# Will this change to a Trainium2 kernel pass its check?

The kernel runs 4 model parts in a row (lintf, samvit, mingru, tinystar) on the 8 cores of one Trainium2 chip. It is written with Tile and Bass and kept as a source tree under src/, which a build step joins into one file. The check builds it, runs it in the instruction-level simulator with the race detector on, and compares the outputs with a reference. The source before the change passes.

## The change

~~~diff
--- a/src/mingru/mlp.py
+++ b/src/mingru/mlp.py
@@ -14,15 +14,15 @@
 def early(p):
     t = p.t
     chain(p, residual(p), [(t("m.order"), t("m.y1")[:, 0:512]), bias_row(p, t("m.rows"), 0, ALL, C.ROWS)], p.bank[RESIDUAL].free, part="first")
-def onto(p, n, mark, bank, free=None):
-    src, dst = p.bank[bank].ap[:, 0 : 4 * C.ROWS].rearrange("p (k r) -> p k r", k=4), p.t("m.yT")[:, n, :, :]
+def onto(p, mark, bank):
+    src, dst = p.bank[bank].ap[:, 0 : 4 * C.ROWS].rearrange("p (k r) -> p k r", k=4), p.t("m.yT")
     m = p.bank[bank].free = p.dve.after(mark).tensor_copy(dst, src)
     outs = [residual(p)[:, j * 128 : j * 128 + 128] for j in range(4)]
-    return add_rows(p, outs, dst, [m, free])
+    return add_rows(p, outs, dst, m)
 def stage(p, trail):
     t, rows = p.t, C.ROWS
     steps = [(r, t("m.gT")[:, r, :]) for r in range(8)]
-    x1 = onto(p, 0, turned_product(p, p.bank[2], t("m.wo"), steps, rows, 4, trail.there), 2)
+    x1 = onto(p, turned_product(p, p.bank[2], t("m.wo"), steps, rows, 4, trail.there), 2)
     spin(p, 1, 6)
     root = t("root")[:, 0:1]
     m = mean_square(p, residual(p), t("m.xn2"), t("root")[:, 1:2], root, C.EPS, x1)
@@ -40,7 +40,7 @@
                 view = lambda bank: bank.ap[:, 0 : 4 * rows].rearrange("p (n r) -> p n r", n=4)
                 g = p.act.after(m).activation(t("m.sg")[:, 4 * c : 4 * c + 4, :], view(p.bank[gb]), FN.Silu)
         hid.append(p.dve.after(m, g).tensor_tensor(t("m.hid")[:, 4 * c : 4 * c + 4, :], view(p.bank[ub]), t("m.sg")[:, 4 * c : 4 * c + 4, :], ALU.mult))
-    steps = [(j, t("m.hid")[:, j, :], hid[j // 4], p.stream.mark("m.down")) for j in range(12)]
-    m = onto(p, 1, turned_product(p, p.bank[0], t("m.down"), steps, rows, 4), 0, xn)
+    steps = [(t("m.hid")[:, j, :], t("m.down")[:, j, :], hid[j // 4], p.stream.mark("m.down")) for j in range(12)]
+    m = chain(p, residual(p), steps, xn, part="next")
     return p.dve.after(m).tensor_copy(t("m.y2"), residual(p))
 
--- a/src/mingru/plan.py
+++ b/src/mingru/plan.py
@@ -43,7 +43,7 @@
         ("m.sg", (128, 12, 40), F32),
         ("m.hid", (128, 12, 40), BF16),
         ("m.y2", (40, 512), BF16),
-        ("m.yT", (128, 2, 4, 40), BF16),
+        ("m.yT", (128, 4, 40), BF16),
     ]),
 ]
 
--- a/src/schedule.py
+++ b/src/schedule.py
@@ -70,10 +70,10 @@
             p.stream.through("m.gate", after=halves.here)
         with p.section("mingru"):
             p.act.engine.preload_act_table(FN.Silu)
-            ahead(p)
             piece = m_windows.stage(p, None)
             pieces = exchange.gather(p, "pieces", t("m.pieces"), t("m.piece").rearrange("p k r -> p (k r)"), piece)
             p.stream.through("m.up", after=pieces.here)
+            ahead(p)
             t_keys.turn(p, range(0, 12), (4, 5, 6, 7), t_keys.double(p))
             warm.spin(p, 1, 7)
             g = m_scan.stage(p, pieces)
~~~

## Review

The diff moves ahead(p) in src/schedule.py from before m_windows.stage to after the stream's m.up request. The schedule around that hunk: what does ahead issue, and what else stands between the old and the new place?

~~~text
$ cat -n src/schedule.py | sed -n '1,80p'
1	from contextlib import ExitStack
2	from src.common import consts, exchange, outputs, slots, warm
3	from src.common.isa import ALU, FN
4	from src.common.program import Program
5	from src.lintf import attend as l_attend
6	from src.lintf import loads as l_loads
7	from src.lintf import mix as l_mix
8	from src.lintf import mlp as l_mlp
9	from src.lintf import plan as l_plan
10	from src.mingru import loads as m_loads
11	from src.mingru import mlp as m_mlp
12	from src.mingru import plan as m_plan
13	from src.mingru import scan as m_scan
14	from src.mingru import windows as m_windows
15	from src.samvit import attend as s_attend
16	from src.samvit import loads as s_loads
17	from src.samvit import mlp as s_mlp
18	from src.samvit import plan as s_plan
19	from src.samvit import scores as s_scores
20	from src.tinystar import attend as t_attend
21	from src.tinystar import keys as t_keys
22	from src.tinystar import loads as t_loads
23	from src.tinystar import mlp as t_mlp
24	from src.tinystar import plan as t_plan
25	from src.tinystar import query as t_query
26	from src.tinystar import total as t_total
27	PLAN = [*consts.PLAN, *slots.PLAN, *l_plan.PLAN, *s_plan.PLAN, *m_plan.PLAN, *t_plan.PLAN]
28	def fill(p, core):
29	    first, second = s_loads.batches(p, core)
30	    m_own, m_late = m_loads.batches(p)
31	    vec, kn, vn, t_first, t_late = t_loads.batches(p, core)
32	    for batches in (first, second, m_own[1:], [kn], m_own[:1], [vec], m_late, t_first, [vn], t_late):
33	        p.stream.add(batches)
34	def ahead(p):
35	    m_scan.ahead(p)
36	    t_query.ahead(p)
37	    p.dve.tensor_scalar(p.t("t.eighth"), p.t("t.rows")[0:2, :], 0.125, None, ALU.mult)
38	def run(tc, ins, outs):
39	    with ExitStack() as stack, tc.manual_schedule():
40	        p = Program(tc, ins, outs, PLAN, stack)
41	        t, nc = p.t, p.nc
42	        p.stream.add(l_loads.batches(p))
43	        side = nc.vector.snap(nc.vector.partition_id() // 4)
44	        p.gathered = slots.gathered(p)
45	        with p.section("lintf"):
46	            p.stream.through("l.rows2")
47	            core = nc.sync.partition_id()
48	            fill(p, core)
49	            consts.make(p)
50	            nc.gpsimd.remote_dma_hostgen_rebase()
51	            k, mine = l_attend.stage(p)
52	            states = exchange.gather(p, "states", t("l.states"), t("l.mine").rearrange("p j f -> p (j f)"), mine)
53	            p.stream.through("s.rows", after=states.here)
54	            y = l_mlp.stage(p, l_mix.stage(p, k, states))
55	            warm.spin(p, 0, 10)
56	            rows = exchange.swap(p, "rows", t("l.pair")[:, 0, :], t("l.pair")[:, 1, :], y)
57	            p.stream.through("s.far", after=rows.here)
58	        with p.section("samvit"):
59	            s_attend.ahead(p)
60	            s_attend.prepare(p)
61	            qk, v = s_attend.stage(p, side)
62	            m_windows.prepare(p)
63	            mT = s_scores.stage(p, qk, v)
64	            heads = exchange.swap(p, "heads", t("s.other"), t("s.mT").rearrange("p j r -> p (j r)"), mT)
65	            p.stream.through("s.down1", after=heads.here)
66	            s_mlp.early(p, mT)
67	            part = s_mlp.stage(p, heads)
68	            exchange.to_first(p, "y0", [(p.gathered["y0"], t("l.pair")[:, 1, :])], None)
69	            halves = exchange.scatter(p, "halves", t("s.halves"), t("s.part"), part, "R (m S j) c -> S (R m j) c", m=4, j=4)
70	            p.stream.through("m.gate", after=halves.here)
71	        with p.section("mingru"):
72	            p.act.engine.preload_act_table(FN.Silu)
73	            ahead(p)
74	            piece = m_windows.stage(p, None)
75	            pieces = exchange.gather(p, "pieces", t("m.pieces"), t("m.piece").rearrange("p k r -> p (k r)"), piece)
76	            p.stream.through("m.up", after=pieces.here)
77	            t_keys.turn(p, range(0, 12), (4, 5, 6, 7), t_keys.double(p))
78	            warm.spin(p, 1, 7)
79	            g = m_scan.stage(p, pieces)
80	            trail = exchange.scatter(p, "trail", t("m.gT"), t("m.g"), g)
~~~

Lines 34-37 show that ahead issues m_scan.ahead, t_query.ahead and a vector write of t.eighth from t.rows; it now follows the gather and the m.up request at lines 75-76. Following m_scan.ahead from line 35: which tiles does it read and write, and does m_scan.stage use them?

~~~text
$ cat -n src/mingru/scan.py | sed -n '1,70p'
1	from src.common.isa import ALU, FN
2	from src.common.mm import chain
3	from src.common.vectors import columns
4	from src.mingru import config as C
5	def ahead(p):
6	    t = p.t
7	    m = columns(p, t("m.cols")[:, 0:2], [(t("m.vec"), [slice(0, 128)])], 2, p.stream.mark("m.vec"), p.act)
8	    p.pool.after(m).tensor_scalar(t("m.cols")[:, 2:3], t("m.cols")[:, 1:2], C.SHIFT, 0.5, ALU.add, ALU.mult)
9	def stage(p, pieces):
10	    t, cols = p.t, p.t("m.cols")
11	    f, u, y = (p.bank[b].ap[:, 0 : C.LENGTH] for b in (4, 5, 6))
12	    x = t("m.pieces").rearrange("p r (k m j) -> p k m r j", k=4, j=4)
13	    over = lambda w: [(w[:, k, :], x[:, k, 0:10, :, :]) for k in range(4)]
14	    mf, mu, my = chain(p, f, over(t("m.wf")), [pieces.there, p.stream.mark("m.wf", "m.wu", "m.wy"), [p.bank[b].free for b in (4, 5, 6)]]), chain(p, u, over(t("m.wu"))), chain(p, y, over(t("m.wy")))
15	    th, keep, feed, trail, side = (t("m." + n) for n in ("th", "keep", "feed", "trail", "side"))
16	    a = p.act.after(mf).activation(th, f, FN.Tanh, bias=cols[:, 2:3], scale=0.5)
17	    k = p.dve.after(a).tensor_scalar(keep, th, 0.5, 0.5, ALU.mult, ALU.add)
18	    b = p.pool.after(a).tensor_scalar(feed, th, -0.5, 0.5, ALU.mult, ALU.add)
19	    d = p.dve.after(mu, b).scalar_tensor_tensor(feed, u, cols[:, 0:1], feed, ALU.add, ALU.mult)
20	    s = p.act.after(my).activation(side, y, FN.Silu)
21	    d = p.dve.after(k, d).tensor_tensor_scan(trail, keep, feed, 0.0, ALU.mult, ALU.add)
22	    split = lambda x, first, n: x[:, first : first + 8 * n].rearrange("p (m s j) -> p s m j", s=8, j=4)
23	    for c, (dst, first, n) in enumerate(((slice(0, C.CRIT), 8 * C.REST, C.CRIT), (slice(C.CRIT, C.ROWS), 0, C.REST))):
24	        out = t("m.g")[:, :, dst].rearrange("p s (m j) -> p s m j", j=4)
25	        m = p.dve.after(d, s).tensor_tensor(out, split(trail, first, n), split(side, first, n), ALU.mult)
26	    return m
~~~

Following exchange.gather from line 75: which engines issue, which semaphores are waited on, and what does pieces.here name?

~~~text
$ cat -n src/common/exchange.py | sed -n '1,75p'
1	from concourse.libnrt import CoreAddress, get_dma_mask_from_physical, logical_to_physical_core_id
2	from concourse.replica_groups import get_cc_xor_peer_info
3	from src.common.isa import GROUP
4	from src.common.lanes import Mark
5	CORES_PER_NODE = 128
6	TO_FIRST = 4 * 16 + 4 * 8
7	class Sent:
8	    def __init__(self, here, there):
9	        self.here, self.there = here, there
10	def _semaphores(p, name):
11	    return [p.tc.alloc_semaphore(f"{name}_{end}", fresh=True) for end in ("in", "out")]
12	def _track(p, arrived, n, dst, sent, m, src):
13	    p.foreign += [(arrived, n, dst), (sent, m, src)]
14	    return Sent(Mark(sent, m), Mark(arrived, n))
15	def flat(marks):
16	    if isinstance(marks, (list, tuple)):
17	        return [m for part in marks for m in flat(part)]
18	    return [] if marks is None else [marks]
19	def _broadcast(p, name, dst, src, ready, **how):
20	    arrived, sent = _semaphores(p, name)
21	    pool, last = p.nc.gpsimd, flat(ready)
22	    p.pool.after(last[:-1])
23	    if not p.entered:
24	        how["bir_kernel_barrier"], p.entered = GROUP, True
25	    trigger = pool.remote_dma_broadcast_einops(dst, src, remote_sem=arrived, local_sem=sent, **how)
26	    if last:
27	        trigger.wait_op(last[-1].sem, last[-1].count, "sem-ge")
28	    return _track(p, arrived, trigger.ins.remote_sem_inc(), dst, sent, pool.remote_dma_broadcast_local_sem_inc, src)
29	def gather(p, name, every, mine, ready):
30	    return _broadcast(p, name, every, mine, ready, repeat="R p f -> S p R f")
31	def scatter(p, name, out, mine, ready, pattern="R p S f -> S p R f", **sizes):
32	    return _broadcast(p, name, out, mine, ready, rearrange=pattern, sizes=sizes or None)
33	def swap(p, name, theirs, mine, ready):
34	    arrived, sent = _semaphores(p, name)
35	    pool = p.nc.gpsimd
36	    for arm in pool.switch_core_id(n=CORES_PER_NODE):
37	        peer = get_cc_xor_peer_info(arm.logical, 4)
38	        pool.wait_ge(ready.sem, ready.count)
39	        pool.remote_dma(theirs, mine, remote_sem=arrived, local_sem=sent, pid=peer.peer_pid, routing_id=peer.peer_routing_id, dma_engine_mask=peer.peer_dma_mask)
40	    n = bin(peer.peer_dma_mask).count("1")
41	    return _track(p, arrived, n, theirs, sent, n, mine)
42	def to_first(p, name, pieces, ready):
43	    arrived, sent = _semaphores(p, name)
44	    pool = p.nc.gpsimd
45	    for arm in pool.switch_core_id(n=CORES_PER_NODE):
46	        rank = arm.logical % 8
47	        here, there = (logical_to_physical_core_id(k) for k in (arm.logical, arm.logical - rank))
48	        first, mask = CoreAddress.from_physical(there), get_dma_mask_from_physical(here, there)
49	        for m in flat(ready):
50	            pool.wait_ge(m.sem, m.count)
51	        for gathered, mine in pieces:
52	            pool.remote_dma(gathered[:, rank, :], mine, remote_sem=arrived, local_sem=sent, pid=first.pnc, routing_id=first.rid, dma_engine_mask=mask)
53	        own = len(pieces) * bin(mask).count("1")
54	        if rank:
55	            pool.nop().then_inc(arrived, len(pieces) * TO_FIRST)
56	        if own < len(pieces) * 16:
57	            pool.nop().then_inc(sent, len(pieces) * 16 - own)
58	    for gathered, mine in pieces:
59	        p.foreign += [(arrived, len(pieces) * TO_FIRST, gathered), (sent, len(pieces) * 16, mine)]
~~~

The hunk of src/mingru/mlp.py removes the turn of the down product and calls chain with part "next" on the residual bank. The whole file before the change: where are chain, turned_product, add_rows and residual defined, and what does early leave open in that bank?

~~~text
$ cat -n src/mingru/mlp.py | sed -n '1,50p'
1	from src.common.isa import ALU, FN
2	from src.common.mm import bias_row, chain
3	from src.common.norm import mean_square
4	from src.common.turn import bf16, turn
5	from src.common.thin import add_rows, turned_product
6	from src.common.vectors import FOUR
7	from src.common.warm import spin
8	from src.mingru import config as C
9	ALL = slice(0, 512)
10	RESIDUAL = 7
11	RING = ((1, 2), (3, 4), (5, 6))
12	def residual(p):
13	    return p.bank[RESIDUAL].ap[: C.ROWS, :]
14	def early(p):
15	    t = p.t
16	    chain(p, residual(p), [(t("m.order"), t("m.y1")[:, 0:512]), bias_row(p, t("m.rows"), 0, ALL, C.ROWS)], p.bank[RESIDUAL].free, part="first")
17	def onto(p, n, mark, bank, free=None):
18	    src, dst = p.bank[bank].ap[:, 0 : 4 * C.ROWS].rearrange("p (k r) -> p k r", k=4), p.t("m.yT")[:, n, :, :]
19	    m = p.bank[bank].free = p.dve.after(mark).tensor_copy(dst, src)
20	    outs = [residual(p)[:, j * 128 : j * 128 + 128] for j in range(4)]
21	    return add_rows(p, outs, dst, [m, free])
22	def stage(p, trail):
23	    t, rows = p.t, C.ROWS
24	    steps = [(r, t("m.gT")[:, r, :]) for r in range(8)]
25	    x1 = onto(p, 0, turned_product(p, p.bank[2], t("m.wo"), steps, rows, 4, trail.there), 2)
26	    spin(p, 1, 6)
27	    root = t("root")[:, 0:1]
28	    m = mean_square(p, residual(p), t("m.xn2"), t("root")[:, 1:2], root, C.EPS, x1)
29	    xn = p.dve.after(m).scalar_tensor_tensor(t("m.xn2"), residual(p), root[:rows, :], t("m.gm"), ALU.mult, ALU.mult)
30	    (m,) = turn(p, t("m.xn2"), (0,), (FOUR,), xn)
31	    h2 = p.dve.after(m).tensor_copy(t("m.h2T"), bf16(p.bank[0])[:, 0 : 4 * rows].rearrange("p (k r) -> p k r", k=4))
32	    p.stream.through("t.wv", after=h2)
33	    hid = []
34	    for c, (gb, ub) in enumerate(RING):
35	        for b, w in ((gb, t("m.gate")), (ub, t("m.up"))):
36	            for n in range(4):
37	                j = 4 * c + n
38	                m = chain(p, p.bank[b].ap[:, n * rows : n * rows + rows], [(w[:, k, j * 128 : j * 128 + 128], t("m.h2T")[:, k, :]) for k in range(4)], [h2, p.stream.mark("m.gate", "m.up"), p.bank[b].free])
39	            if b == gb:
40	                view = lambda bank: bank.ap[:, 0 : 4 * rows].rearrange("p (n r) -> p n r", n=4)
41	                g = p.act.after(m).activation(t("m.sg")[:, 4 * c : 4 * c + 4, :], view(p.bank[gb]), FN.Silu)
42	        hid.append(p.dve.after(m, g).tensor_tensor(t("m.hid")[:, 4 * c : 4 * c + 4, :], view(p.bank[ub]), t("m.sg")[:, 4 * c : 4 * c + 4, :], ALU.mult))
43	    steps = [(j, t("m.hid")[:, j, :], hid[j // 4], p.stream.mark("m.down")) for j in range(12)]
44	    m = onto(p, 1, turned_product(p, p.bank[0], t("m.down"), steps, rows, 4), 0, xn)
45	    return p.dve.after(m).tensor_copy(t("m.y2"), residual(p))
~~~

Scan.py lines 7-8 show columns given p.act and a pool write of m.cols[:, 2:3], and line 16 reads it waiting only on mf; exchange.py line 25 triggers from gpsimd, so that write now follows the trigger. In mlp.py, early leaves part "first" in bank 7. From the diff and those lines: who touches m.cols, m.vec, m.down, t.eighth and the calls ahead and double?

~~~text
$ grep -rnE 'm\.(cols|vec|down|yT)"|t\.(eighth|rows|double|vec)"|def (ahead|double|turn|columns|chain|turned_product|add_rows|after|mark|through)\b' src
src/tinystar/query.py:8:def ahead(p):
src/tinystar/query.py:11:    columns(p, t("t.cols"), parts, 3, p.stream.mark("t.vec"), p.act)
src/tinystar/query.py:14:    pool.after(p.stream.mark("t.vec")).tensor_copy(t("t.sel"), t("t.pick"))
src/tinystar/query.py:59:    k = chain(p, kb.ap[:, 0:B], cols_by(t("t.hT"), wk, slice(0, 128)) + [bias_col(p, t("t.rows"), C.ROW_K, slice(0, 128), B)], [hT, p.doubled])
src/tinystar/query.py:64:    steps = rows_by(t("t.hT"), t("t.wv"), slice(0, 64)) + [bias_row(p, t("t.rows"), C.ROW_V, slice(0, 64), B)]
src/tinystar/mlp.py:31:        steps = [(t("t.sel"), t("t.x1")[:, C.COLS[c]]), bias_row(p, t("t.eighth"), C.ROW_DOWN, C.COLS[c], C.TOTAL)] + [(t("t.hid")[:, j, :], t("t.down")[:, j, C.COLS[c]], hid[j], p.stream.mark("t.down")) for j in range(3)]
src/tinystar/plan.py:9:        ("t.rows", (4, 768), BF16),
src/tinystar/plan.py:10:        ("t.eighth", (2, 768), BF16),
src/tinystar/loads.py:29:        Batch("t.vec", wide_loads([i(n) for n in C.WIDE], t("t.wide")) + tall_loads([i(n) for n in C.TALL], t("t.tall")) + [
src/tinystar/loads.py:30:            (t("t.rows")[0:1, :], row("b_o")),
src/tinystar/loads.py:31:            (t("t.rows")[1:2, :], row("b_down")),
src/tinystar/loads.py:32:            (t("t.rows")[2:3, 0:64], row("b_k")),
src/tinystar/loads.py:33:            (t("t.rows")[2:3, 64:128], row("b_k")),
src/tinystar/loads.py:34:            (t("t.rows")[3:4, 0:64], row("b_v")),
src/tinystar/residual.py:12:        bias = bias_col(p, t("t.rows"), C.ROW_O, slice(j * 128, j * 128 + 128), B)
src/tinystar/keys.py:2:def turn(p, seqs, banks, ready=None):
src/tinystar/keys.py:13:def double(p):
src/samvit/mlp.py:46:    p.stream.through("t.vec", after=h2[0])
src/samvit/attend.py:11:def ahead(p):
src/schedule.py:34:def ahead(p):
src/schedule.py:37:    p.dve.tensor_scalar(p.t("t.eighth"), p.t("t.rows")[0:2, :], 0.125, None, ALU.mult)
src/schedule.py:81:            p.stream.through("m.down", after=trail.here)
src/common/mm.py:1:def chain(p, out, steps, ready=None, part=None):
src/common/turn.py:4:def turn(p, src, banks, tiles, ready):
src/common/stream.py:19:    def through(self, name, after=None):
src/common/stream.py:51:    def mark(self, *names):
src/common/lanes.py:17:    def after(self, *marks):
src/common/vectors.py:24:def columns(p, cols, parts, bank, ready, lane):
src/common/thin.py:1:def turned_product(p, bank, w, steps, rows, tiles, ready=None, onto=False):
src/common/thin.py:10:def add_rows(p, outs, src, mark, fresh=()):
src/mingru/mlp.py:18:    src, dst = p.bank[bank].ap[:, 0 : 4 * C.ROWS].rearrange("p (k r) -> p k r", k=4), p.t("m.yT")[:, n, :, :]
src/mingru/mlp.py:43:    steps = [(j, t("m.hid")[:, j, :], hid[j // 4], p.stream.mark("m.down")) for j in range(12)]
src/mingru/mlp.py:44:    m = onto(p, 1, turned_product(p, p.bank[0], t("m.down"), steps, rows, 4), 0, xn)
src/mingru/plan.py:6:        ("m.vec", (2, 128), BF16),
src/mingru/plan.py:7:        ("m.cols", (128, 3), F32),
src/mingru/plan.py:23:        ("m.down", (128, 12, 512), BF16),
src/mingru/plan.py:46:        ("m.yT", (128, 2, 4, 40), BF16),
src/mingru/loads.py:10:    small = Batch("m.vec", tall_loads([i("b_u"), i("b_f")], t("m.vec")) + [
src/mingru/scan.py:5:def ahead(p):
src/mingru/scan.py:7:    m = columns(p, t("m.cols")[:, 0:2], [(t("m.vec"), [slice(0, 128)])], 2, p.stream.mark("m.vec"), p.act)
(42 lines in all)
~~~

Mlp.py line 2 imports chain from src.common.mm, and the hunk passes four-part steps with part "next" and a mark xn. Following chain: does it take tuples of that shape, which operand comes first, and which start and stop flags does part set?

~~~text
$ cat -n src/common/mm.py | sed -n '1,50p'
1	def chain(p, out, steps, ready=None, part=None):
2	    for i, (a, b, *marks) in enumerate(steps):
3	        last = i == len(steps) - 1
4	        lane = p.pe.after(ready, marks)
5	        m = (lane if last else lane.quiet).matmul(out, a, b, start=part != "next" and i == 0, stop=last, skip_group_check=part is not None)
6	    return m
7	def rows_by(xT, w, cols):
8	    return [(xT[:, k, :], w[:, k, cols]) for k in range(xT.shape[1])]
9	def cols_by(xT, w, cols):
10	    return [(w[:, k, cols], xT[:, k, :]) for k in range(xT.shape[1])]
11	def bias_row(p, stack, i, cols, rows):
12	    n = i + 1
13	    return (p.t("ident")[:n, i : i + 1].to_broadcast([n, rows]), stack[:n, cols])
14	def bias_col(p, stack, i, cols, rows):
15	    n = i + 1
16	    return (stack[:n, cols], p.t("ident")[:n, i : i + 1].to_broadcast([n, rows]))
~~~

Exchange.py line 4 imports Mark from src.common.lanes, and line 22 calls p.pool.after. Following that import: do the lanes add waits between engines on their own for a write such as scan.py line 8, or does only an explicit after order accesses?

~~~text
$ cat -n src/common/lanes.py | sed -n '1,80p'
1	EPOCH = [0]
2	class Mark:
3	    def __init__(self, sem, count):
4	        self.sem, self.count, self.epoch = sem, count, EPOCH[0]
5	class Quiet:
6	    def __init__(self, lane):
7	        self.lane = lane
8	    def __getattr__(self, op):
9	        return lambda *args, **how: self.lane.issue(op, False, args, how)
10	class Lane:
11	    def __init__(self, name, engine, sem):
12	        self.name, self.engine, self.sem = name, engine, sem
13	        self.quiet = Quiet(self)
14	        self.begin()
15	    def begin(self):
16	        self.count, self.covered, self.seen, self.touched = 0, True, {}, {}
17	    def after(self, *marks):
18	        for m in marks:
19	            if isinstance(m, (list, tuple)):
20	                self.after(*m)
21	            elif m is not None and m.epoch == EPOCH[0] and self.seen.get(id(m.sem), 0) < m.count:
22	                self.engine.wait_ge(m.sem, m.count)
23	                self.seen[id(m.sem)] = m.count
24	        return self
25	    def issue(self, op, marked, args, how):
26	        for a in (*args, *how.values()):
27	            tensor = getattr(a, "tensor", None)
28	            if tensor is not None and tensor.name not in self.touched:
29	                self.touched[tensor.name] = a
30	        inst = getattr(self.engine, op)(*args, **how)
31	        self.covered = marked
32	        if not marked:
33	            return None
34	        inst.then_inc(self.sem, 1)
35	        self.count += 1
36	        return Mark(self.sem, self.count)
37	    def __getattr__(self, op):
38	        return lambda *args, **how: self.issue(op, True, args, how)
~~~

Lanes.py lines 17-24 make a wait solely from marks given to after, with an epoch test; mm.py line 2 takes (a, b, marks). Scan.py line 8 hands on no mark for m.cols[:, 2:3]. Scan.py line 14 waits on bank frees 4 to 6. From schedule.py line 77: does t_keys.turn, or double, give those frees a path from a later pool mark?

~~~text
$ cat -n src/tinystar/keys.py | sed -n '1,40p'
1	from src.common.turn import bf16
2	def turn(p, seqs, banks, ready=None):
3	    t = p.t
4	    for n, b in enumerate(seqs):
5	        bank = p.bank[banks[n % len(banks)]]
6	        dst = bf16(bank)[:, 0:384]
7	        for i in range(3):
8	            lane = p.pe.after(ready, bank.free)
9	            src = t("t.kn")[:, b, 2 * i : 2 * i + 2, :].rearrange("p j e -> p (j e)")
10	            m = (lane if i == 2 else lane.quiet).transpose(dst[:, i * 128 : i * 128 + 128], src, t("ident"))
11	        out = t("t.kT")[:, b, :, :].rearrange("p i n -> p (i n)")
12	        bank.free = p.dve.after(m).tensor_copy(out, dst) if n % 2 else p.act.after(m).copy(out, dst)
13	def double(p):
14	    t = p.t
15	    return p.dve.tensor_copy(t("t.kn")[64:128, :, 5, :], t("t.kn")[0:64, :, 5, :])
~~~

The grep showed query.py lines 8-14 as the second part of ahead, with columns on p.act and a pool copy to t.sel; schedule.py line 35 runs m_scan.ahead before it. From schedule.py line 36: which engines write there, into which bank, and does any mark from the pool reach the ACT lane or p.doubled before scan.py line 16?

~~~text
$ cat -n src/tinystar/query.py | sed -n '1,58p'
1	from src.common.isa import ALU, FN
2	from src.common.mm import bias_col, bias_row, chain, cols_by, rows_by
3	from src.common.norm import centred, statistics
4	from src.common.turn import bf16
5	from src.common.vectors import JOINED, REPEATED, SIX, columns
6	from src.tinystar import config as C
7	B = C.SEQS
8	def ahead(p):
9	    t, pool = p.t, p.pool
10	    parts = [(t("t.wide"), JOINED), (t("t.wide"), SIX), (t("t.tall"), [slice(0, 128)])]
11	    columns(p, t("t.cols"), parts, 3, p.stream.mark("t.vec"), p.act)
12	    pool.tensor_copy(t("t.swap")[:, 0:64], t("ident")[:, 64:128])
13	    pool.tensor_copy(t("t.swap")[:, 64:128], t("ident")[:, 0:64])
14	    pool.after(p.stream.mark("t.vec")).tensor_copy(t("t.sel"), t("t.pick"))
15	def prepare(p):
16	    pool, t = p.pool, p.t
17	    p.act.engine.preload_act_table(FN.Exp)
18	    p.zeros = [pool.memset(t("t.qq"), 0.0), pool.memset(t("t.pr")[:, :, 1, 320:384], 0.0)]
19	def affine(p, out, src, tiles, gain, bias, mark):
20	    four = p.t("t.cols")[:, tiles : tiles + 24].rearrange("p (k v) -> p k v", v=4)
21	    column = lambda v: four[:, :, v : v + 1].to_broadcast([128, 6, B])
22	    m = p.dve.after(mark).tensor_tensor(p.t("t.hf"), src, column(gain), ALU.mult)
23	    return p.dve.after(m).tensor_tensor(out, p.t("t.hf"), column(bias), ALU.add)
24	def turned(p, xn, tiles, bank, mark):
25	    dst = bf16(p.bank[bank])[:, 0 : 6 * B]
26	    for n, s in enumerate(tiles):
27	        lane = p.pe.after(mark, p.bank[bank].free)
28	        m = (lane if n == 5 else lane.quiet).transpose(dst[:, n * B : n * B + B], xn[:, s], p.t("ident")[:B, :B])
29	    return m, dst.rearrange("p (k r) -> p k r", k=6)
30	def stage(p):
31	    t, cols = p.t, p.t("t.cols")
32	    x = t("m.y2")[:B, :]
33	    root = statistics(p, x, C.CHUNKS, t("stat"), t("mean"), t("root")[:, 0:1], C.EPS, None)
34	    xn = centred(p, t("t.xn")[:, 0:512], x, t("mean"), t("root")[:, 0:1], root)
35	    m, src = turned(p, t("t.xn")[:, 0:512], REPEATED, 0, xn)
36	    hT = affine(p, t("t.hT"), src, C.TILES_A, C.GAIN_A, C.BIAS_A, m)
37	    p.bank[0].free = hT
38	    p.doubled = p.dve.tensor_copy(t("t.wk")[:, :, 1, :], t("t.wk")[:, :, 0, :])
39	    p.stream.through("t.down", after=hT)
40	    q, qb = None, p.bank[1]
41	    for j in range(6):
42	        q = chain(p, qb.ap[:, j * B : j * B + B], cols_by(t("t.hT"), t("t.wq"), slice(j * 128, j * 128 + 128)), hT)
43	    out = qb.ap[:, 0 : 6 * B].rearrange("p (k r) -> p k r", k=6)
44	    bias = cols[:, C.BIAS_Q : C.BIAS_Q + 6].rearrange("p (k a) -> p k a", a=1).to_broadcast([128, 6, B])
45	    q = p.dve.after(q).tensor_tensor(t("t.hf"), out, bias, ALU.add)
46	    q = p.dve.after(q).tensor_scalar(t("t.qT"), t("t.hf"), C.SCALE, None, ALU.mult)
47	    s = chain(p, p.bank[0].ap[:, 0 : 6 * B], [(t("t.swap"), t("t.qT").rearrange("p k r -> p (k r)"))], [q, p.bank[0].free])
48	    swapped = p.bank[0].ap[:, 0 : 6 * B].rearrange("p (k r) -> p k r", k=6)
49	    marks = []
50	    for lo, even, odd in ((0, t("t.qT"), swapped), (64, swapped, t("t.qT"))):
51	        for first, src in ((0, even), (6, odd)):
52	            dst, part = t("t.qq")[lo : lo + 64, :, first : first + 6], src[lo : lo + 64, :, :].rearrange("p k r -> p r k")
53	            marks.append(p.act.after(s, p.zeros).copy(dst, part) if src is swapped else p.dve.after(s, p.zeros).tensor_copy(dst, part))
54	    p.bank[0].free = marks
55	    return marks, new_key(p, hT), new_rows(p, hT)
56	def new_key(p, hT):
57	    t, kb = p.t, p.bank[2]
58	    wk = t("t.wk").rearrange("p k a e -> p k (a e)")
~~~

Scan.py line 7 calls columns with bank 2 and p.act, and the grep put its definition at src/common/vectors.py line 24. Following that definition: which engine turns the rows, which copies to m.cols, what frees bank 2, and what does the returned mark cover?

~~~text
$ cat -n src/common/vectors.py | sed -n '1,50p'
1	from src.common.isa import BF16
2	def every(step, k, start=0):
3	    return slice(start + k, start + 128 * step, step)
4	FOUR = [every(4, k) for k in range(4)]
5	SIX = [every(6, k) for k in range(6)]
6	JOINED = FOUR + [every(2, k, 512) for k in range(2)]
7	REPEATED = FOUR + [every(2, k) for k in range(2)]
8	def tiled(src, joined=False):
9	    if joined:
10	        return [src[0:512, :].rearrange("(p k) n -> p k n", k=4), src[512:768, :].rearrange("(p k) n -> p k n", k=2)]
11	    return src.rearrange("(p k) n -> p k n", p=128)
12	def pieces(tile, src, first, last, step):
13	    return [(tile[:, k : k + step, :], src[:, k : k + step, :]) for k in range(first, last, step)]
14	def wide_loads(vectors, stack):
15	    return [(stack[i : i + 1, : v.shape[0]], v.rearrange("(a n) -> a n", a=1)) for i, v in enumerate(vectors)]
16	def tall_loads(vectors, stack):
17	    loads, at = [], 0
18	    for v in vectors:
19	        n = v.shape[0] // 128
20	        loads.append((stack[at : at + n, :], v.rearrange("(a n) -> a n", n=128)))
21	        at += n
22	    assert at == stack.shape[0]
23	    return loads
24	def columns(p, cols, parts, bank, ready, lane):
25	    dst = p.bank[bank].ap.bitcast(BF16)
26	    at, todo = 0, [(stack, s) for stack, slices in parts for s in slices]
27	    for i, (stack, s) in enumerate(todo):
28	        rows = stack.shape[0]
29	        step = rows + rows % 2
30	        lane_ = p.pe.after(ready, p.ident_ready, p.bank[bank].free)
31	        m = (lane_ if i == len(todo) - 1 else lane_.quiet).transpose(dst[:, at : at + rows], stack[:, s], p.t("ident")[:rows, :rows])
32	        at += step
33	    src = dst[:, 0:at]
34	    out = lane.after(m).copy(cols[:, 0:at], src) if lane is p.act else lane.after(m).tensor_copy(cols[:, 0:at], src)
35	    p.bank[bank].free = out
36	    return out
~~~

Scan.py line 7, query.py lines 8-14 and vectors.py lines 24-36 show banks 2 and 3 turned on PE, copied on ACT, freed by that copy; keys.py line 15 doubles on DVE and line 12 frees by DVE or ACT, so no pool mark appears there. From schedule.py line 74: does m_windows.stage use banks 2 or 3?

~~~text
$ cat -n src/mingru/windows.py | sed -n '1,60p'
1	from src.common.isa import ALU, FN
2	from src.common.mm import chain
3	from src.common.turn import bf16, turn
4	from src.common.vectors import FOUR
5	from src.mingru import config as C
6	N = C.OWN
7	def prepare(p):
8	    t, ident = p.t, p.t("ident")
9	    p.pool.tensor_tensor(t("m.fold"), ident[:, 0:64], ident[:, 64:128], ALU.add)
10	    p.pool.tensor_copy(t("m.order")[:, 0 : C.CRIT], ident[:N, C.REST : C.ROWS])
11	    p.pool.tensor_copy(t("m.order")[:, C.CRIT : C.ROWS], ident[:N, 0 : C.REST])
12	def stage(p, halves):
13	    t, fold, src = p.t, p.t("m.fold"), p.t("s.halves")
14	    low, twin, high = p.bank[0], p.bank[1], p.bank[2]
15	    a = chain(p, low.ap[:N, :], [(fold, src[:, 0:512])], [halves, low.free])
16	    b = chain(p, twin.ap[:N, :], [(fold, src[:, 0:512])], twin.free)
17	    c = chain(p, high.ap[:N, 0:256], [(fold, src[:, 512:768])], high.free)
18	    y = p.dve.after(a).tensor_copy(t("m.y1")[:, 0:512], low.ap[:N, :])
19	    total, root = t("m.total")[:, 0:1], t("m.total")[:, 1:2]
20	    s = p.act.after(b).activation(t("m.junk"), twin.ap[:N, :], FN.Square, accum_out=total)
21	    s = p.dve.after(s).tensor_scalar(root, total, 1.0 / C.WIDTH, C.EPS, ALU.mult, ALU.add)
22	    s = p.pool.after(s).tensor_tensor(root, root, t("half")[:N, :], ALU.pow)
23	    xn = p.dve.after(y, s).scalar_tensor_tensor(t("m.xn"), t("m.y1")[:, 0:512], root, t("m.ga"), ALU.mult, ALU.mult)
24	    c = p.act.after(c).copy(t("m.y1")[:, 512:768], high.ap[:N, 0:256])
25	    (m,) = turn(p, t("m.xn"), (3,), (FOUR,), xn)
26	    turned = bf16(p.bank[3])[:, 0 : 4 * N].rearrange("p (k r) -> p k r", k=4)
27	    piece = p.dve.after(m).tensor_copy(t("m.piece"), turned[:, :, 0 : C.SENT])
28	    low.free, twin.free, high.free, p.bank[3].free = y, s, c, piece
29	    return piece
~~~

Vectors.py lines 34-36 return the ACT copy's mark and scan.py line 8 drops the pool's mark. Open beside it are the pool's other uses and the weight indexing of turned_product, which the grep put in src/common/thin.py. From scan.py line 8 and the mlp.py hunk: which lines name the pool, gpsimd, spin or slices of w, and does one hand ACT or PE a later pool mark?

~~~text
$ grep -rnE 'pool\b.*[.(]|gpsimd|def spin|w\[:, (j|r|k|i|s|n)|in steps|m\.down|dma_start' src
src/tinystar/query.py:9:    t, pool = p.t, p.pool
src/tinystar/query.py:12:    pool.tensor_copy(t("t.swap")[:, 0:64], t("ident")[:, 64:128])
src/tinystar/query.py:13:    pool.tensor_copy(t("t.swap")[:, 64:128], t("ident")[:, 0:64])
src/tinystar/query.py:14:    pool.after(p.stream.mark("t.vec")).tensor_copy(t("t.sel"), t("t.pick"))
src/tinystar/query.py:16:    pool, t = p.pool, p.t
src/tinystar/query.py:18:    p.zeros = [pool.memset(t("t.qq"), 0.0), pool.memset(t("t.pr")[:, :, 1, 320:384], 0.0)]
src/tinystar/mlp.py:15:    outs = [low[:, j * 128 : j * 128 + 128] for j in range(4)] + [high[:, j * 128 : j * 128 + 128] for j in range(2)]
src/schedule.py:50:            nc.gpsimd.remote_dma_hostgen_rebase()
src/schedule.py:81:            p.stream.through("m.down", after=trail.here)
src/schedule.py:103:        nc.scalar.dma_start(out=p.outs[3], in_=t("t.all").rearrange("p s c -> p (s c)"))
src/common/mm.py:8:    return [(xT[:, k, :], w[:, k, cols]) for k in range(xT.shape[1])]
src/common/mm.py:10:    return [(w[:, k, cols], xT[:, k, :]) for k in range(xT.shape[1])]
src/common/norm.py:8:    return p.pool.after(m).tensor_tensor(root[:rows, :], root[:rows, :], p.t("half")[:rows, :], ALU.pow)
src/common/norm.py:23:    return p.pool.after(m).tensor_tensor(root[:rows, :], root[:rows, :], p.t("half")[:rows, :], ALU.pow)
src/common/warm.py:1:def spin(p, bank, count, after=None):
src/common/outputs.py:2:    p.nc.sync.dma_start(out=out.rearrange("(r p) f -> p r f", p=128), in_=gathered)
src/common/outputs.py:7:        p.nc.sync.dma_start(out=rows[first : first + count, j, :, :], in_=mine[at : at + count, j, :, :])
src/common/stream.py:43:            engine.dma_start(out=dst, in_=src).then_inc(self.ring[slot], 16)
src/common/consts.py:13:    pool, ident, flip = p.pool, p.t("ident"), p.t("flip")
src/common/consts.py:14:    a = pool.memset(ident, 0.0)
src/common/consts.py:15:    p.ident_ready = pool.after(a).affine_select(ident, ident, [[-1, 128]], ALU.not_equal, 1.0, base=0, channel_multiplier=1)
src/common/consts.py:16:    pool.memset(p.t("half"), -0.5)
src/common/consts.py:17:    a = pool.memset(flip, 0.0)
src/common/consts.py:18:    pool.after(a).affine_select(flip, flip, [[1, 128]], ALU.not_equal, 1.0, base=-127, channel_multiplier=1)
src/common/gelu.py:13:                m = (lane if last else lane.quiet).matmul(bank.ap[:, (j - g) * rows : (j - g + 1) * rows], w[:, k, j * 128 : j * 128 + 128], xT[:, k, :], start=k == 0, stop=k == deep - 1)
src/common/thin.py:7:                bank.ap[:, j * rows : (j + 1) * rows], w[:, k, j * 128 : j * 128 + 128], x,
src/common/exchange.py:21:    pool, last = p.nc.gpsimd, flat(ready)
src/common/exchange.py:22:    p.pool.after(last[:-1])
src/common/exchange.py:25:    trigger = pool.remote_dma_broadcast_einops(dst, src, remote_sem=arrived, local_sem=sent, **how)
src/common/exchange.py:28:    return _track(p, arrived, trigger.ins.remote_sem_inc(), dst, sent, pool.remote_dma_broadcast_local_sem_inc, src)
src/common/exchange.py:35:    pool = p.nc.gpsimd
src/common/exchange.py:36:    for arm in pool.switch_core_id(n=CORES_PER_NODE):
src/common/exchange.py:38:        pool.wait_ge(ready.sem, ready.count)
src/common/exchange.py:39:        pool.remote_dma(theirs, mine, remote_sem=arrived, local_sem=sent, pid=peer.peer_pid, routing_id=peer.peer_routing_id, dma_engine_mask=peer.peer_dma_mask)
src/common/exchange.py:44:    pool = p.nc.gpsimd
src/common/exchange.py:45:    for arm in pool.switch_core_id(n=CORES_PER_NODE):
src/common/exchange.py:50:            pool.wait_ge(m.sem, m.count)
src/common/exchange.py:52:            pool.remote_dma(gathered[:, rank, :], mine, remote_sem=arrived, local_sem=sent, pid=first.pnc, routing_id=first.rid, dma_engine_mask=mask)
src/common/exchange.py:55:            pool.nop().then_inc(arrived, len(pieces) * TO_FIRST)
src/common/exchange.py:57:            pool.nop().then_inc(sent, len(pieces) * 16 - own)
(54 lines in all)
~~~

Windows.py lines 22-29 show a pool mark that DVE awaits before the piece, and frees set on banks 0 to 3, of which ahead awaits those of banks 2 and 3. The grep printed 40 of 54 lines and none there hands ACT or PE a pool mark issued between the moved write and scan.py line 16. The stream's issuing engine and the indexing of m.down were not read. Does the check report m.cols?

## Verdict

1. The change runs ahead after the pieces gather, and sums the down product directly in bank 7.
2. m.cols[:, 2:3]: the pool writes it at scan.py line 8, and ACT reads it as bias at line 16, waiting only on mf. The write's mark is dropped, and lanes.py lines 17-24 wait only on given marks.
3. Before, the pool issued that write ahead of the pow at windows.py line 22. DVE awaited the pow at line 23, then came piece, the gather trigger (exchange.py lines 25-27), pieces.there and mf. That chain covered the write.
4. Now the write follows both pow and trigger on the pool. The path to mf carries pieces.there and frees of banks 4 to 6; keys.py line 12 sets those frees from ACT or DVE, and line 15 doubles on DVE. The next pool operation of the scan, line 18, itself waits on a. The write waits on ACT's earlier copy, which gives no order the other way.
5. Banks 2 and 3: windows.py line 28 sets their frees, and vectors.py line 30 awaits them. This point is closed.
6. Down product: mm.py lines 2-5 take the tuples, keep bank 7 with start false and await xn, so the norm's read is ordered. The layout of m.down is open, likely rows by j.
7. The stream's engine is open; a blocked order there weighs less.
8. Step 4 weighs most: unordered write and read, likely reported although the write is early in time.

Forecast: data race.

## The check

~~~text
tile_stack_lintf_samvit_mingru_tinystar.py: 46 modules, 1575 lines
E   concourse.bass_interp.WorkerRaceCondition: Worker process crashed during simulation: 1 (exit code 1), 2 (exit code 1), 3 (exit code 1), 4 (exit code 1), 5 (exit code 1), 6 (exit code 1), 7 (exit code 1), 8 (exit code 1)
E   Worker 1 raised bass_rust.RaceCondition: Single-core race (core 0)
E   READ(timed_kernel/m.cols_2383) without proper synchronization with prior op WRITE(timed_kernel/m.cols_2383) which is Pool instruction #20, but this READ is only synchronized with Pool instructions through #19.
E   Prior Instruction I-2389 :  PL TensorScalarPtr wait:S[lane_act]>=65 out=[dt.float32@timed_kernel/m.cols_2383_set+2:[[3, 128], [1, 1]]] in=[dt.float32@timed_kernel/m.cols_2383_set+1:[[3, 128], [1, 1]], 1.5, 0.5] op0=AluOpType.add reverse0=False op1=AluOpType.mult reverse1=False apply_transpose=False is_tensor_scalar_addr=False is_scalar_tensor_tensor=False is_tensor_tensor_scan=False negate_second_output=False  update:S[lane_pool]++1 layer=timed_kernel
E   Current Instruction I-2515 : ACT Activation wait:S[lane_pe]>=84 out=[dt.float32@timed_kernel/m.th_2509_set:[[320, 128], [1, 320]]] in=[dt.float32@pair2_set:[[1024, 128], [1, 320]], dt.float32@timed_kernel/m.cols_2383_set+2:[[3, 128], [1, 1]], 0.5, 0] func=ActivationFunctionType.Tanh  update:S[lane_act]++1 layer=timed_kernel
E   Prior WRITE AP: PhysicalAccessPattern(ap=[[3, 128], [1, 1]], offset=2, dtype=dt.float32, dynamic_ap_info=None, memref='timed_kernel/m.cols_2383', memsetref='timed_kernel/m.cols_2383_set', shape_register=None, bass_ap=None)
E   Current READ AP: PhysicalAccessPattern(ap=[[3, 128], [1, 1]], offset=2, dtype=dt.float32, dynamic_ap_info=None, memref='timed_kernel/m.cols_2383', memsetref='timed_kernel/m.cols_2383_set', shape_register=None, bass_ap=None)
E   Shadow view of prior WRITE:834
E   Shadow view of current READ:834
E   Prior Instruction Traceback:
E     File "test_sim_stack_lintf_samvit_mingru_tinystar.py", line 1161, in test_tile_stack_lintf_samvit_mingru_tinystar
E       _rtest()
E     File "test_sim_stack_lintf_samvit_mingru_tinystar.py", line 867, in test_tile_stack_lintf_samvit_mingru_tinystar
E       _ret = tile_stack_lintf_samvit_mingru_tinystar_kernel(tc, ins, outs)
E     File "src/main.py:16, in tile_stack_lintf_samvit_mingru_tinystar_kernel
E       schedule__run(tc, ins, outs)
E     File "src/schedule.py:76, in schedule__run
E       schedule__ahead(p)
E     File "src/schedule.py:35, in schedule__ahead
E       mingru_scan__ahead(p)
E     File "src/mingru/scan.py:8, in mingru_scan__ahead
E       p.pool.after(m).tensor_scalar(t("m.cols")[:, 2:3], t("m.cols")[:, 1:2], mingru_config__SHIFT, 0.5, common_isa__ALU.add, common_isa__ALU.mult)
E     File "src/common/lanes.py:38, in <lambda>
E       return lambda *args, **how: self.issue(op, True, args, how)
E     File "src/common/lanes.py:30, in issue
E       inst = getattr(self.engine, op)(*args, **how)
E   Current Instruction Traceback:
E     File "test_sim_stack_lintf_samvit_mingru_tinystar.py", line 1161, in test_tile_stack_lintf_samvit_mingru_tinystar
E       _rtest()
E     File "test_sim_stack_lintf_samvit_mingru_tinystar.py", line 867, in test_tile_stack_lintf_samvit_mingru_tinystar
E       _ret = tile_stack_lintf_samvit_mingru_tinystar_kernel(tc, ins, outs)
E     File "src/main.py:16, in tile_stack_lintf_samvit_mingru_tinystar_kernel
E       schedule__run(tc, ins, outs)
E     File "src/schedule.py:79, in schedule__run
E       g = mingru_scan__stage(p, pieces)
E     File "src/mingru/scan.py:16, in mingru_scan__stage
E       a = p.act.after(mf).activation(th, f, common_isa__FN.Tanh, bias=cols[:, 2:3], scale=0.5)
E     File "src/common/lanes.py:38, in <lambda>
E       return lambda *args, **how: self.issue(op, True, args, how)
E     File "src/common/lanes.py:30, in issue
E       inst = getattr(self.engine, op)(*args, **how)
E   caused by RuntimeError: in instruction I-2515: OpDebugInfo(OpDebugInfoData { op_name: None, tensorizer_id: None, filename: Some("tile_stack_lintf_samvit_mingru_tinystar.py"), lineno: Some(94), bass_funcname: Some("common_lanes__Lane.issue"), kernel_name: Some("test_tile_stack_lintf_samvit_mingru_tinystar:timed_kernel"), 
E   (The other workers' errors are in this exception's `raised`, and on stderr.)
1 failed
~~~

## Finding the cause

The check reports m.cols: ACT at scan.py line 16 is synchronized with Pool only through #19, while the write of line 8 is Pool #20. The indexing of m.down was left open. From the mlp.py hunk: how do turned_product and add_rows index their tiles, and which flags do they leave in bank 7 for the chain that the change adds?

~~~text
$ cat -n src/common/thin.py | sed -n '1,30p'
1	def turned_product(p, bank, w, steps, rows, tiles, ready=None, onto=False):
2	    for i, (k, x, *marks) in enumerate(steps):
3	        for j in range(tiles):
4	            last = i == len(steps) - 1 and j == tiles - 1
5	            lane = p.pe.after(ready, marks, None if onto else bank.free)
6	            m = (lane if last else lane.quiet).matmul(
7	                bank.ap[:, j * rows : (j + 1) * rows], w[:, k, j * 128 : j * 128 + 128], x,
8	                start=i == 0 and j == 0 and not onto, stop=last, skip_group_check=True)
9	    return m
10	def add_rows(p, outs, src, mark, fresh=()):
11	    for j, out in enumerate(outs):
12	        lane = p.pe.after(mark)
13	        m = (lane if j == len(outs) - 1 else lane.quiet).matmul(out, src[:, j, :], p.t("ident"), start=j in fresh, stop=True, skip_group_check=True)
14	    return m
~~~

The race message names Pool #19 against #20, and schedule.py line 76 is the moved place of ahead after the m.up request. The engine that issues the stream's loads was left open. From that line: which engine waits on pieces.here for m.up, and can the wait stand ahead of the writes in ahead?

~~~text
$ cat -n src/common/stream.py | sed -n '1,70p'
1	from src.common.isa import F32
2	from src.common.lanes import Mark
3	RING = 32
4	IN_FLIGHT = 4_000_000
5	LARGE = 60_000
6	class Batch:
7	    def __init__(self, name, loads, queue="sync"):
8	        self.name, self.loads, self.queue = name, loads, queue
9	class Stream:
10	    def __init__(self, program):
11	        self.nc = program.nc
12	        self.ring = [program.tc.alloc_semaphore(f"load{i}") for i in range(RING)]
13	        self.order, self.issued = [], 0
14	        self.begin()
15	    def begin(self):
16	        self.count, self.live, self.done, self.flying = [0] * RING, {}, [], []
17	    def add(self, batches):
18	        self.order += batches
19	    def through(self, name, after=None):
20	        self.hold(after)
21	        while True:
22	            batch = self.order.pop(0)
23	            self.issue(batch)
24	            if batch.name == name:
25	                return
26	    def hold(self, mark):
27	        if mark is not None:
28	            self.nc.sync.wait_ge(mark.sem, mark.count)
29	    def issue(self, batch):
30	        large = size_of(batch.loads[0][0]) >= LARGE
31	        groups = [[load] for load in batch.loads] if large else [batch.loads]
32	        self.live[batch.name] = [self.load(group, getattr(self.nc, batch.queue)) for group in groups]
33	    def load(self, loads, engine):
34	        slot = self.issued % RING
35	        self.issued += 1
36	        if self.count[slot]:
37	            engine.wait_ge(self.ring[slot], self.count[slot])
38	        self.count[slot] += 16 * len(loads)
39	        mark = Mark(self.ring[slot], self.count[slot])
40	        if engine is self.nc.sync:
41	            self.make_room(sum(size_of(dst) for dst, _ in loads), mark)
42	        for dst, src in loads:
43	            engine.dma_start(out=dst, in_=src).then_inc(self.ring[slot], 16)
44	        self.done += [(mark, dst) for dst, _ in loads]
45	        return mark
46	    def make_room(self, size, mark):
47	        while self.flying and sum(n for n, _ in self.flying) + size > IN_FLIGHT:
48	            _, oldest = self.flying.pop(0)
49	            self.nc.sync.wait_ge(oldest.sem, oldest.count)
50	        self.flying.append((size, mark))
51	    def mark(self, *names):
52	        return [self.live.get(n) for n in names]
53	    def finish(self, done):
54	        for mark, ap in self.done:
55	            t = ap.tensor
56	            done.setdefault((mark.sem, mark.count), []).append(t[tuple(slice(None) for _ in t.shape)])
57	def size_of(ap):
58	    n = 4 if ap.dtype == F32 else 2
59	    for k in ap.shape:
60	        n *= k
61	    return n
~~~

The two tracebacks pass through scan.py line 8, whose returned mark is dropped, and line 16, which takes mf alone. A cure hands that mark from ahead to stage, as query.py line 38 does with p.doubled. From those lines: is the name p.shifted free, and who else reads m.cols, t.sel, t.swap or t.eighth?

~~~text
$ grep -rnE 'shifted|cols\[:, |t\.(sel|swap|eighth)"|"down|m\.down|w_down|__slots__|__setattr__' src
src/main.py:9:    spec["samvit_pos_bias"] = spec["samvit_w_down"] = ("core_a", None)
src/main.py:13:    spec["tinystar_w_up"], spec["tinystar_b_up"], spec["tinystar_w_down"] = (None, ALL), (ALL,), (ALL, None)
src/tinystar/query.py:12:    pool.tensor_copy(t("t.swap")[:, 0:64], t("ident")[:, 64:128])
src/tinystar/query.py:13:    pool.tensor_copy(t("t.swap")[:, 64:128], t("ident")[:, 0:64])
src/tinystar/query.py:14:    pool.after(p.stream.mark("t.vec")).tensor_copy(t("t.sel"), t("t.pick"))
src/tinystar/query.py:44:    bias = cols[:, C.BIAS_Q : C.BIAS_Q + 6].rearrange("p (k a) -> p k a", a=1).to_broadcast([128, 6, B])
src/tinystar/query.py:47:    s = chain(p, p.bank[0].ap[:, 0 : 6 * B], [(t("t.swap"), t("t.qT").rearrange("p k r -> p (k r)"))], [q, p.bank[0].free])
src/tinystar/mlp.py:31:        steps = [(t("t.sel"), t("t.x1")[:, C.COLS[c]]), bias_row(p, t("t.eighth"), C.ROW_DOWN, C.COLS[c], C.TOTAL)] + [(t("t.hid")[:, j, :], t("t.down")[:, j, C.COLS[c]], hid[j], p.stream.mark("t.down")) for j in range(3)]
src/tinystar/plan.py:10:        ("t.eighth", (2, 768), BF16),
src/tinystar/plan.py:12:        ("t.sel", (12, 96), BF16),
src/tinystar/plan.py:13:        ("t.swap", (128, 128), BF16),
src/tinystar/loads.py:41:    return *own, first, [plain("wo", "w_o"), Batch("t.up", [(t("t.up"), tiled(i("w_up")))]), plain("down", "w_down")]
src/samvit/config.py:13:    return cols[:, at : at + 1]
src/samvit/loads.py:11:    up, down = tiled(i("w_up")), i("w_down").rearrange("(k p) n -> p k n", p=128)
src/samvit/attend.py:43:        q = p.dve.after(q).tensor_scalar(t("s.qT")[:, j, :], qb.ap[:, 0:128], cols[:, C.BIAS_Q + j : C.BIAS_Q + j + 1], C.SCALE, ALU.add, ALU.mult)
src/samvit/attend.py:45:        k = p.act.after(k).activation(t("s.kT")[:, j, :], kb.ap[:, 0:128], FN.Identity, bias=cols[:, C.BIAS_K + j : C.BIAS_K + j + 1])
src/schedule.py:37:    p.dve.tensor_scalar(p.t("t.eighth"), p.t("t.rows")[0:2, :], 0.125, None, ALU.mult)
src/schedule.py:81:            p.stream.through("m.down", after=trail.here)
src/common/vectors.py:34:    out = lane.after(m).copy(cols[:, 0:at], src) if lane is p.act else lane.after(m).tensor_copy(cols[:, 0:at], src)
src/common/gelu.py:15:            marks.append(p.act.after(m).activation(hid[:, j, :], bank.ap[:, (j - g) * rows : (j - g + 1) * rows], FN.Gelu_apprx_tanh, bias=cols[:, bias + j : bias + j + 1]))
src/mingru/mlp.py:43:    steps = [(t("m.hid")[:, j, :], t("m.down")[:, j, :], hid[j // 4], p.stream.mark("m.down")) for j in range(12)]
src/mingru/plan.py:23:        ("m.down", (128, 12, 512), BF16),
src/mingru/loads.py:16:    return own, [split("gate", "w_mgate"), split("up", "w_mup"), plain("down", "w_mdown")]
src/mingru/scan.py:16:    a = p.act.after(mf).activation(th, f, FN.Tanh, bias=cols[:, 2:3], scale=0.5)
src/mingru/scan.py:19:    d = p.dve.after(mu, b).scalar_tensor_tensor(feed, u, cols[:, 0:1], feed, ALU.add, ALU.mult)
src/lintf/config.py:10:    return cols[:, at : at + 1]
src/lintf/attend.py:13:    ready = columns(p, cols[:, 0:8], [(t("l.wide_a"), FOUR)], 7, p.stream.mark("l.wide_a"), p.act)
~~~

Thin.py line 7 slices m.down as mlp.py line 43 does, by j and then columns, and stream.py line 28 holds the SP queue (nc.sync), so neither blocks ahead. The grep printed no other use of shifted and no __slots__ in src. Does the check pass once scan.py line 16 waits on the mark of line 8?

The message names m.cols: ACT reads column 2 as the Tanh bias at src/mingru/scan.py line 16 while synchronized with Pool only through #19, and Pool #20, the tensor_scalar of line 8, writes it. Line 8 drops its mark and line 16 waits only on mf. Before the change, Pool issued the write ahead of the pow at src/mingru/windows.py line 22; DVE awaits that pow at line 23, and piece, the gather and mf follow, so the write was covered. The line ahead(p), moved below p.stream.through("m.up", after=pieces.here) in src/schedule.py, puts the write after the pow and the gather's trigger. The path to mf then carries no Pool count that includes #20. The patch hands the mark of line 8 to line 16.

~~~diff
--- a/src/mingru/scan.py
+++ b/src/mingru/scan.py
@@ -5,7 +5,7 @@
 def ahead(p):
     t = p.t
     m = columns(p, t("m.cols")[:, 0:2], [(t("m.vec"), [slice(0, 128)])], 2, p.stream.mark("m.vec"), p.act)
-    p.pool.after(m).tensor_scalar(t("m.cols")[:, 2:3], t("m.cols")[:, 1:2], C.SHIFT, 0.5, ALU.add, ALU.mult)
+    p.shifted = p.pool.after(m).tensor_scalar(t("m.cols")[:, 2:3], t("m.cols")[:, 1:2], C.SHIFT, 0.5, ALU.add, ALU.mult)
 def stage(p, pieces):
     t, cols = p.t, p.t("m.cols")
     f, u, y = (p.bank[b].ap[:, 0 : C.LENGTH] for b in (4, 5, 6))
@@ -13,7 +13,7 @@
     over = lambda w: [(w[:, k, :], x[:, k, 0:10, :, :]) for k in range(4)]
     mf, mu, my = chain(p, f, over(t("m.wf")), [pieces.there, p.stream.mark("m.wf", "m.wu", "m.wy"), [p.bank[b].free for b in (4, 5, 6)]]), chain(p, u, over(t("m.wu"))), chain(p, y, over(t("m.wy")))
     th, keep, feed, trail, side = (t("m." + n) for n in ("th", "keep", "feed", "trail", "side"))
-    a = p.act.after(mf).activation(th, f, FN.Tanh, bias=cols[:, 2:3], scale=0.5)
+    a = p.act.after(mf, p.shifted).activation(th, f, FN.Tanh, bias=cols[:, 2:3], scale=0.5)
     k = p.dve.after(a).tensor_scalar(keep, th, 0.5, 0.5, ALU.mult, ALU.add)
     b = p.pool.after(a).tensor_scalar(feed, th, -0.5, 0.5, ALU.mult, ALU.add)
     d = p.dve.after(mu, b).scalar_tensor_tensor(feed, u, cols[:, 0:1], feed, ALU.add, ALU.mult)
~~~

The check likely passes. ACT waits for Pool #20 before the Tanh, and Pool #20 waits only on an ACT copy issued earlier, so no cycle arises. The down product summed directly in bank 7 keeps the weight indexing of m.down and likely stays within tolerance.

~~~text
tile_stack_lintf_samvit_mingru_tinystar.py: 46 modules, 1575 lines
Relative error of output 0 in the simulator: 2.730e-03
Relative error of output 1 in the simulator: 4.127e-03
Relative error of output 2 in the simulator: 5.168e-03
Relative error of output 3 in the simulator: 6.173e-03
1 passed
~~~

The fix was run again with one part left out at a time (lines of the changed kernel):
- src/mingru/scan.py:8: needed; without it: E   AttributeError: 'common_program__Program' object has no attribute 'shifted'
- src/mingru/scan.py:16: needed; without it: E   concourse.bass_interp.WorkerRaceCondition: Worker process crashed during simulation: 3 (exit code 1), 6 (exit code 1), 7 (exit code 1), 8 (exit code 1)

## Why

In src/mingru/scan.py, Pool writes m.cols[:, 2:3] at line 8 and ACT reads it as the Tanh bias at line 16, which waited only on mf. Before the change, ahead ran before m_windows.stage, so the write preceded the Pool pow at windows.py line 22; DVE awaits that pow, and piece, the gather and mf follow. The change issues the write after the pow and the gather's trigger. The check raised RaceCondition: ACT was synchronized with Pool through #19, while the write was #20. With line 16 also waiting on the write's mark, the check passed; without that wait it raised WorkerRaceCondition. No run undid the move of ahead alone.

The Tanh's read of m.cols held when its waits covered the Pool write, through the pow's chain or the write's own mark, and failed when they stopped before it.

Read before the verdict: src/schedule.py:1-80, src/mingru/scan.py:1-70, src/common/exchange.py:1-75, src/mingru/mlp.py:1-50, src/common/mm.py:1-50, src/common/lanes.py:1-80, src/tinystar/keys.py:1-40, src/tinystar/query.py:1-58, src/common/vectors.py:1-50, src/mingru/windows.py:1-60.
